# Will this change to a Trainium2 kernel pass its check?

The kernel runs 3 model parts in a row (whispe, codegen350, persimmon) on the 8 cores of one Trainium2 chip. It is written with Tile and Bass and kept as a source tree under src/, which a build step joins into one file. The check builds it, runs it in the instruction-level simulator with the race detector on, and compares the outputs with a reference. The source before the change passes.

## The change

~~~diff
--- a/src/common/attention.py
+++ b/src/common/attention.py
@@ -12,12 +12,13 @@
         return min(2 * b + 2, self.keys // 128) if self.causal else self.keys // 128
     def first(self, b, k):
         return max(0, 128 * k - 256 * b) if self.causal else 0
-def score_half(K, A, r, b, T):
-    S, m = K.sem, K.mem
+def score_half(K, A, r, b, T, banks=None):
+    S, m, banks = K.sem, K.mem, banks or A.score_banks
     q0 = 256 * b + 128 * T
     top = q0 + 128 if A.causal else A.keys
-    out = [m.bank(A.score_banks[h], 2 if A.keys > 512 else 1) for h in range(2)]
-    K.pe.wait_ge(S.mx, 4 * r + 2 * T)
+    out = [m.bank(banks[h], 2 if A.keys > 512 else 1) for h in range(2)]
+    if banks == A.score_banks:
+        K.pe.wait_ge(S.mx, 4 * r + 2 * T)
     spans = [(k, min(top, k + 512)) for k in range(0, top, 512)]
     for k0, k1 in spans:
         for h in range(2):
@@ -29,8 +30,8 @@
         for h in range(2):
             K.pe.matmul(out[h][:, q0:top], lhsT=m.ident[:], rhs=m.mask_qk[:], start=False, stop=True).then_inc(S.sc, 1)
     K.dve.wait_ge(S.sc, 4 * r + 2 * T + 2)
-    n = A.score_banks[1] - A.score_banks[0]
-    both = m.bank(A.score_banks[0], 2 * n).rearrange("q (h k) -> q h k", h=2)[:, :, 0:top]
+    n = banks[1] - banks[0]
+    both = m.bank(banks[0], 2 * n).rearrange("q (h k) -> q h k", h=2)[:, :, 0:top]
     K.dve.tensor_reduce(out=m.mcol[:, r % 2, T::2], in_=both, axis=AX.X, op=ALU.max, negate=True).then_inc(S.mx, 2)
 def maxima_row(K, A, r, b):
     S, m, n = K.sem, K.mem, A.piece0[r]
@@ -51,6 +52,7 @@
     if n >= 2:
         K.pe.wait_ge(S.ex, n - 1)
     diagonal = A.causal and 128 * k >= 256 * b
+    K.pe.matmul(bank[:, 0:256], lhsT=m.ident[:], rhs=m.qn[:, 0:256], start=True, stop=True)
     for h in range(2):
         at = 256 * h + f
         ins = K.pe.matmul(bank[:, at : 256 * h + 256], lhsT=m.ka[:, h, 128 * k : 128 * k + 128], rhs=m.qa[:, h, 256 * b + f : 256 * b + 256], start=True, stop=not diagonal)
--- a/src/common/vectors.py
+++ b/src/common/vectors.py
@@ -1,16 +1,14 @@
 from src.common.kit import BF, rows_of
 def quad_tables(K):
     S, m = K.sem, K.mem
-    K.pe.wait_ge(S.qe, 9)
     for a in range(4):
-        K.pe.matmul(m.bank(4 + a)[:, 0:256], lhsT=m.spread[rows_of(a)][0:4], rhs=m.vecq[rows_of(a)][0:4], start=True, stop=True).then_inc(S.tp4, 1)
+        K.pe.matmul(m.bank(a)[:, 0:256], lhsT=m.spread[rows_of(a)][0:4], rhs=m.vecq[rows_of(a)][0:4], start=True, stop=True).then_inc(S.tp4, 1)
     for a in (0, 2):
         K.act.wait_ge(S.tp4, a + 2)
-        K.act.copy(out=m.tableq[:, a : a + 2, :], in_=m.bank(4 + a, 2).rearrange("p (a c) -> p a c", a=2)[:, :, 0:256]).then_inc(S.tq4, 1)
+        K.act.copy(out=m.tableq[:, a : a + 2, :], in_=m.bank(a, 2).rearrange("p (a c) -> p a c", a=2)[:, :, 0:256]).then_inc(S.tq4, 1)
 def later_vectors(K):
     S, m = K.sem, K.mem
     out = m.bank(7).bitcast(BF)
-    K.pe.wait_ge(S.tq4, 2)
     for v in range(4):
         part = m.vecb[:, v:256:2] if v < 2 else m.vecb[:, 128 * (v - 2) : 128 * (v - 1)]
         ins = K.pe.transpose(out[:, 32 * v : 32 * v + 24], part, m.ident[0:24, 0:24])
--- a/src/schedule.py
+++ b/src/schedule.py
@@ -25,7 +25,9 @@
 def whispe_heads(K):
     A = first.HEADS
     K.act.preload_act_table_set("exp_and_others")
-    consts.warm(K, 44, 6)
+    vectors.quad_tables(K)
+    consts.warm(K, 36, 6)
+    K.pe.wait_ge(K.sem.tq4, 2)
     stats(K, 0)
     for i in (0, 1):
         norm_in.normalize(K, i)
@@ -50,15 +52,14 @@
     keep(K, 2)
     exchange.hello(K)
     tables.widen(K)
-    vectors.quad_tables(K)
     K.pe.wait_ge(K.sem.hev, 20)
     K.pe.wait_ge(K.sem.hevv, 4)
-    for T in range(2):
-        attention.score_half(K, A, 0, 0, T)
-        K.pe.wait_ge(K.sem.tq4, 2)
-        consts.warm(K, (12, 20)[T], 6)
+    attention.score_half(K, A, 0, 0, 0)
+    K.pe.wait_ge(K.sem.qe, 9)
+    consts.warm(K, 8, 4)
+    attention.score_half(K, A, 0, 0, 1, banks=(4, 6))
+    attention.maxima_row(K, A, 0, 0)
     vectors.later_vectors(K)
-    attention.maxima_row(K, A, 0, 0)
     tables.turn(K)
     K.pe.wait_ge(K.sem.aug, 12)
 def stats(K, b):
@@ -69,21 +70,23 @@
         qkv.keep(K, b, x)
 def whispe_rounds(K):
     A = first.HEADS
+    ahead = {(0, 0): (1, 0), (0, 3): (1, 1), (0, 5): (2, 0), (1, 2): (2, 1)}
     for b in range(3):
         for k in range(6):
             attention.piece(K, A, b, b, k)
             if k:
                 attention.values(K, A, b, b, k - 1)
-            if b < 2 and k in (1, 3):
-                attention.score_half(K, A, b + 1, b + 1, k // 2)
+            if (b, k) in ahead:
+                r, T = ahead[b, k]
+                attention.score_half(K, A, r, r, T)
             if b == 2 and k == 0:
                 quadnorm.combine(K, 0)
                 oproj.finish(K, 0)
-            if b == 2 and k == 2:
+            if b == 2 and k == 3:
                 quadnorm.turn(K, 0, 0)
-            if b and k == 3:
+            if b and k == 4:
                 oproj.turn(K, b - 1)
-            if b and k == 4:
+            if b and k == 5:
                 oproj.project(K, b - 1)
         if b < 2:
             attention.maxima_row(K, A, b + 1, b + 1)
@@ -92,6 +95,7 @@
             exchange.wait_hello(K)
         oproj.deal_mix(K, b)
     quadnorm.combine(K, 1)
+    consts.warm(K, 16, 0)
 def whispe_ffn(K):
     for m in range(4):
         ffn1.up(K, 0, m)
@@ -111,26 +115,22 @@
         if m == 1:
             quadnorm.turn(K, 2, 2)
     ffn1.down_first(K, 1)
+    pieces1(K, 1)
+    deal1(K, 1)
     out1.add(K, 0)
     norm2.read(K, 0)
-    pieces1(K, 1)
-    deal1(K, 1)
-    quadnorm.combine(K, 3)
-    norm2.finish(K, 0)
     for m in range(4):
         ffn1.up(K, 2, m)
         if m == 1:
-            quadnorm.turn(K, 3, 0)
+            quadnorm.combine(K, 3)
+            norm2.finish(K, 0)
+    ffn1.down_first(K, 2)
+    quadnorm.turn(K, 3, 0)
     out1.add(K, 1)
     norm2.read(K, 1)
-    ffn1.down_first(K, 2)
+    pieces1(K, 2)
     quadnorm.combine(K, 4)
     norm2.finish(K, 1)
-    pieces1(K, 2)
-    quadnorm.turn(K, 4, 1)
-    deal1(K, 2)
-    out1.send(K, 0)
-    out1.send(K, 1)
 def pieces1(K, b):
     for n, T in ffn1.PIECES:
         ffn1.down(K, b, n, T)
@@ -140,6 +140,10 @@
 def codegen(K):
     A = second.HEADS
     heads2(K, 0)
+    quadnorm.turn(K, 4, 1)
+    deal1(K, 2)
+    out1.send(K, 0)
+    out1.send(K, 1)
     ffn2.up(K, 0, 0)
     ffn2.gelu(K, 0, 0)
     heads2(K, 1)
~~~

## Review

The diff moves vectors.quad_tables to the head of whispe_heads, drops its wait on S.qe, and reorders scores, pieces and sends in src/schedule.py. This look reads the schedule before the change: what stands on each side of the moved calls, and what other calls lie between them?

~~~text
$ cat -n src/schedule.py | sed -n '1,80p'
1	from src.codegen350 import config as second
2	from src.codegen350 import ffn as ffn2
3	from src.codegen350 import loads as loads2
4	from src.codegen350 import norm as norm2
5	from src.codegen350 import out as out2
6	from src.codegen350 import qkv as qkv2
7	from src.codegen350 import tables
8	from src.common import attention, consts, exchange, quadnorm, stream, vectors
9	from src.common.exchange import SENT, SHARED
10	from src.persimmon import config as third
11	from src.persimmon import ffn as ffn3
12	from src.persimmon import loads as loads3
13	from src.persimmon import norm as norm3
14	from src.persimmon import out as out3
15	from src.whispe import config as first
16	from src.whispe import ffn as ffn1
17	from src.whispe import loads as loads1
18	from src.whispe import norm_in, oproj, qkv
19	from src.whispe import out as out1
20	def prelude(K):
21	    consts.vectors(K)
22	    consts.units(K)
23	    consts.masks(K)
24	    consts.first_columns(K)
25	def whispe_heads(K):
26	    A = first.HEADS
27	    K.act.preload_act_table_set("exp_and_others")
28	    consts.warm(K, 44, 6)
29	    stats(K, 0)
30	    for i in (0, 1):
31	        norm_in.normalize(K, i)
32	        norm_in.turn(K, i)
33	    consts.warm(K, 12, 6)
34	    stats(K, 1)
35	    norm_in.gain(K, 0)
36	    for i in (2, 3):
37	        norm_in.normalize(K, i)
38	        norm_in.turn(K, i)
39	    stats(K, 2)
40	    qkv.project(K, 0)
41	    norm_in.gain(K, 1)
42	    keep(K, 0)
43	    for i in (4, 5):
44	        norm_in.normalize(K, i)
45	        norm_in.turn(K, i)
46	    qkv.project(K, 1)
47	    norm_in.gain(K, 2)
48	    keep(K, 1)
49	    qkv.project(K, 2)
50	    keep(K, 2)
51	    exchange.hello(K)
52	    tables.widen(K)
53	    vectors.quad_tables(K)
54	    K.pe.wait_ge(K.sem.hev, 20)
55	    K.pe.wait_ge(K.sem.hevv, 4)
56	    for T in range(2):
57	        attention.score_half(K, A, 0, 0, T)
58	        K.pe.wait_ge(K.sem.tq4, 2)
59	        consts.warm(K, (12, 20)[T], 6)
60	    vectors.later_vectors(K)
61	    attention.maxima_row(K, A, 0, 0)
62	    tables.turn(K)
63	    K.pe.wait_ge(K.sem.aug, 12)
64	def stats(K, b):
65	    for i in (2 * b, 2 * b + 1):
66	        norm_in.stats(K, i)
67	def keep(K, b):
68	    for x in range(3):
69	        qkv.keep(K, b, x)
70	def whispe_rounds(K):
71	    A = first.HEADS
72	    for b in range(3):
73	        for k in range(6):
74	            attention.piece(K, A, b, b, k)
75	            if k:
76	                attention.values(K, A, b, b, k - 1)
77	            if b < 2 and k in (1, 3):
78	                attention.score_half(K, A, b + 1, b + 1, k // 2)
79	            if b == 2 and k == 0:
80	                quadnorm.combine(K, 0)
~~~

The schedule showed quad_tables at line 53, after every qkv.project and keep in whispe_heads, and now it would stand before stats and norm_in. Its matmuls move from banks 4 to 7 to banks 0 to 3 without the wait on S.qe. Which lines in src/ use a PSUM bank, name score_banks, or touch S.qe, S.tp4, S.tq4, vecq and spread?

~~~text
$ grep -rnE 'bank\(|_banks|\bqe\b|\btp4\b|\btq4\b|vecq|\bspread\b' src
src/schedule.py:58:        K.pe.wait_ge(K.sem.tq4, 2)
src/common/arena.py:37:    ("vecq", [128, 256], BF), ("spread", [128, 128], BF), ("tableq", [128, 4, 256], BF),
src/common/arena.py:63:    def bank(self, i, n=1):
src/common/consts.py:30:        nc.gpsimd.tensor_copy(out=m.spread[rows][0:4].rearrange("p (j t) -> p j t", j=4), in_=unit)
src/common/consts.py:41:        load(m.vecq[rows_of(a)][0:4], ins[n].rearrange("(j c) -> j c", j=4))
src/common/consts.py:54:    out = K.mem.bank(7).bitcast(BF)
src/common/consts.py:61:        K.pe.matmul(K.mem.bank(bank)[:, 0:128], lhsT=K.mem.ident[:], rhs=K.mem.ident[:], start=True, stop=True)
src/common/vectors.py:4:    K.pe.wait_ge(S.qe, 9)
src/common/vectors.py:6:        K.pe.matmul(m.bank(4 + a)[:, 0:256], lhsT=m.spread[rows_of(a)][0:4], rhs=m.vecq[rows_of(a)][0:4], start=True, stop=True).then_inc(S.tp4, 1)
src/common/vectors.py:8:        K.act.wait_ge(S.tp4, a + 2)
src/common/vectors.py:9:        K.act.copy(out=m.tableq[:, a : a + 2, :], in_=m.bank(4 + a, 2).rearrange("p (a c) -> p a c", a=2)[:, :, 0:256]).then_inc(S.tq4, 1)
src/common/vectors.py:12:    out = m.bank(7).bitcast(BF)
src/common/vectors.py:13:    K.pe.wait_ge(S.tq4, 2)
src/common/fold.py:4:    S, m, out = K.sem, K.mem, K.mem.bank(6)[:, 0:256]
src/common/fold.py:19:    K.dve.tensor_tensor(out=m.y[:, f, :], in0=m.bank(6)[:, 0:256], in1=residual, op=ALU.add).then_inc(S.yq, 1)
src/common/quadnorm.py:4:def chain_bank(K, q):
src/common/quadnorm.py:5:    return K.mem.bank(7 if q < 3 else 6)
src/common/quadnorm.py:16:    K.pe.matmul(chain_bank(K, q)[:, 256:258], lhsT=m.quad[:].rearrange("k j t -> k (j t)"), rhs=m.mv[:, q, :], start=True, stop=True).then_inc(S.cmo, 1)
src/common/quadnorm.py:19:    mom = chain_bank(K, q)[:, 256:258]
src/common/quadnorm.py:39:    out = chain_bank(K, q).bitcast(BF)[:, 640:896]
src/common/attention.py:9:    score_banks: tuple
src/common/attention.py:19:    out = [m.bank(A.score_banks[h], 2 if A.keys > 512 else 1) for h in range(2)]
src/common/attention.py:32:    n = A.score_banks[1] - A.score_banks[0]
src/common/attention.py:33:    both = m.bank(A.score_banks[0], 2 * n).rearrange("q (h k) -> q h k", h=2)[:, :, 0:top]
src/common/attention.py:37:    out = m.bank(4 + n % 2).bitcast(BF)[64:65, 0:512]
src/common/attention.py:48:    bank = m.bank(4 + n % 2)
src/common/attention.py:67:    bank = m.bank(A.mix_bank)
src/common/attention.py:84:    rows = m.bank(A.mix_bank)[:, 0:260].rearrange("q (g c) -> q g c", g=4)
src/common/ffn.py:4:    return K.mem.bank(t % 4 // 2)[:, 256 * (t % 2) : 256 * (t % 2) + 256]
src/common/ffn.py:22:            K.mem.bank(2 + d % 4), lhsT=l[:, 128 * T : 128 * T + 128], rhs=r[:, 512 * n : 512 * n + 512],
src/common/ffn.py:33:    (K.act.copy if T == 0 else K.dve.tensor_copy)(out=dst, in_=K.mem.bank(2 + d % 4)).then_inc((S.ea, S.ev)[T], 1)
src/common/sems.py:4:    q qe aug
src/common/sems.py:10:    col colv tab tp4 tq4
src/whispe/config.py:4:HEADS = Attention(keys=768, causal=False, piece0={0: 0, 1: 6, 2: 12}, score_banks=(0, 2), mix_bank=6)
src/whispe/norm_in.py:23:    return K.mem.bank(2 * (b % 2), 2).bitcast(BF).rearrange("p (c t) -> p c t", c=8)
src/whispe/qkv.py:6:    return K.mem.bank(4 + b % 2)
src/whispe/qkv.py:8:    return K.mem.bank(6 + b % 2)[:, 0:256]
src/whispe/qkv.py:12:        K.pe.wait_ge(S.qe, 3)
src/whispe/qkv.py:31:        K.act.copy(out=m.v[:, 2 * b : 2 * b + 2, :, 0:64], in_=bank_v(K, b).rearrange("p (T h c) -> p T h c", T=2, h=2)).then_inc(S.qe, 1)
src/whispe/qkv.py:39:    K.act.activation(out=out, in_=src, func=ACT.Identity, bias=bias).then_inc(S.qe, 1)
(54 lines in all)
~~~

The grep gave 40 of 54 matching lines, so that list is not complete; it shows vecq loaded at src/common/consts.py:41, spread written on gpsimd at line 30 and a second bank-7 user at line 54. Do those writes carry a wait that reaches the tensor engine, and which banks does warm write?

~~~text
$ cat -n src/common/consts.py | sed -n '1,66p'
1	from src.common.kit import ALU, AX, BF, F32, row, rows_of
2	def units(K):
3	    nc, m = K.nc, K.mem
4	    nc.gpsimd.memset(m.ident[:], 1.0)
5	    nc.gpsimd.affine_select(out=m.ident[:], in_=m.ident[:], pattern=[[-1, 128]], compare_op=ALU.is_equal, fill=0.0, base=0, channel_multiplier=1)
6	    nc.vector.memset(m.ones[:], 1.0)
7	    nc.vector.memset(m.half[:], -0.5)
8	    nc.vector.memset(m.sel[:], 0.0)
9	    nc.vector.tensor_reduce(out=m.s16[:], in_=m.ident[:].rearrange("k (r p) -> k p r", r=8), axis=AX.X, op=ALU.add)
10	    for T in range(2):
11	        nc.vector.tensor_copy(out=m.sel[:, T, 16 * T : 16 * T + 16], in_=m.s16[:])
12	    nc.vector.tensor_reduce(out=m.s32[:], in_=m.ident[:].rearrange("k (j t) -> k t j", j=4), axis=AX.X, op=ALU.add)
13	    for j in range(4):
14	        nc.vector.tensor_scalar(out=m.quad[:, j, :], in0=m.s32[:], scalar1=0.25, scalar2=None, op0=ALU.mult)
15	def masks(K):
16	    nc, m = K.nc, K.mem
17	    for mask, sign in ((m.mask_qk, 1), (m.mask_kq, -1)):
18	        nc.gpsimd.memset(mask[:], 0.0)
19	        nc.gpsimd.affine_select(out=mask[:], in_=mask[:], pattern=[[-sign, 128]], compare_op=ALU.is_ge, fill=-1e30, base=0, channel_multiplier=sign)
20	    pairs, unit = (t[:].rearrange("k (i e) -> k i e", e=2) for t in (m.swap, m.ident))
21	    nc.vector.tensor_scalar(out=pairs[:, :, 0], in0=unit[:, :, 1], scalar1=-1.0, scalar2=None, op0=ALU.mult)
22	    nc.vector.tensor_copy(out=pairs[:, :, 1], in_=unit[:, :, 0])
23	    for t, eng in ((m.ka, nc.gpsimd), (m.qa, nc.vector)):
24	        eng.memset(t[64:128].rearrange("p h t -> p (h t)").bitcast(F32), 0.0)
25	    nc.gpsimd.memset(m.ka[64:65, :, :], 1.0)
26	    nc.gpsimd.memset(m.v[:, :, :, 64:65], 1.0)
27	    for a in range(4):
28	        rows = rows_of(a)
29	        unit = m.ident[rows, 32 * a : 32 * a + 4][0:4].unsqueeze(2).broadcast_to([4, 4, 32])
30	        nc.gpsimd.tensor_copy(out=m.spread[rows][0:4].rearrange("p (j t) -> p j t", j=4), in_=unit)
31	def vectors(K):
32	    nc, m, ins = K.nc, K.mem, K.ins
33	    w = lambda n: ins["whispe_" + n]
34	    load = lambda dst, src: nc.scalar.dma_start(out=dst, in_=src)
35	    for at, n in ((0, "g_a"), (4, "b_a")):
36	        load(m.veca[at : at + 4, :], w(n).rearrange("(j c) -> j c", j=4))
37	    load(m.veca[8:9, 0:128], row(w("b_q")))
38	    load(m.veca[8:9, 128:256], row(w("b_k")))
39	    load(m.bv1[:], row(w("b_v")))
40	    for a, n in enumerate(("whispe_g_m", "whispe_b_m", "codegen350_g_a", "codegen350_b_a")):
41	        load(m.vecq[rows_of(a)][0:4], ins[n].rearrange("(j c) -> j c", j=4))
42	    at = 0
43	    for n in ("whispe_b_up", "codegen350_b_up", "persimmon_b_up", "persimmon_g_m", "persimmon_b_m"):
44	        src = ins[n].rearrange("(r c) -> r c", c=256)
45	        load(m.vecb[at : at + src.shape[0]], src)
46	        at += src.shape[0]
47	    for t, n in ((m.rcos, "cos"), (m.rsin, "sin")):
48	        load(t[:], ins["codegen350_" + n].rearrange("(i p) f -> p i f", p=128))
49	    load(m.bo1[:], row(w("b_o")))
50	    load(m.bd12[0:1], row(w("b_down")))
51	    load(m.bd12[32:33], row(ins["codegen350_b_down"]))
52	def first_columns(K):
53	    nc, m = K.nc, K.mem
54	    out = K.mem.bank(7).bitcast(BF)
55	    for v in range(4):
56	        part = m.veca[:, v:256:2] if v < 2 else m.veca[:, 128 * (v - 2) : 128 * (v - 1)]
57	        nc.tensor.transpose(out[:, 32 * v : 32 * v + 9], part, m.ident[0:9, 0:9])
58	    nc.vector.tensor_copy(out=m.cola[:], in_=out[:, 0:128].rearrange("p (v r) -> p v r", v=4)[:, :, 0:9])
59	def warm(K, n, bank):
60	    for _ in range(n):
61	        K.pe.matmul(K.mem.bank(bank)[:, 0:128], lhsT=K.mem.ident[:], rhs=K.mem.ident[:], start=True, stop=True)
~~~

The diff edits both score_half and piece. This look reads src/common/attention.py: which engine waits come before the score matmuls, and what do the waits in piece, values and maxima_row cover?

~~~text
$ cat -n src/common/attention.py | sed -n '1,80p'
1	from dataclasses import dataclass
2	from src.common.kit import ACT, ALU, AX, BF, block, heads
3	SCALE = 0.125
4	@dataclass(frozen=True)
5	class Attention:
6	    keys: int
7	    causal: bool
8	    piece0: dict
9	    score_banks: tuple
10	    mix_bank: int
11	    def chunks(self, b):
12	        return min(2 * b + 2, self.keys // 128) if self.causal else self.keys // 128
13	    def first(self, b, k):
14	        return max(0, 128 * k - 256 * b) if self.causal else 0
15	def score_half(K, A, r, b, T):
16	    S, m = K.sem, K.mem
17	    q0 = 256 * b + 128 * T
18	    top = q0 + 128 if A.causal else A.keys
19	    out = [m.bank(A.score_banks[h], 2 if A.keys > 512 else 1) for h in range(2)]
20	    K.pe.wait_ge(S.mx, 4 * r + 2 * T)
21	    spans = [(k, min(top, k + 512)) for k in range(0, top, 512)]
22	    for k0, k1 in spans:
23	        for h in range(2):
24	            last = not A.causal and k1 == top
25	            ins = K.pe.matmul(out[h][:, k0:k1], lhsT=m.qn[heads(h), q0 : q0 + 128], rhs=m.kn[heads(h), k0:k1], start=True, stop=not A.causal or k1 < top)
26	            if last:
27	                ins.then_inc(S.sc, 1)
28	    if A.causal:
29	        for h in range(2):
30	            K.pe.matmul(out[h][:, q0:top], lhsT=m.ident[:], rhs=m.mask_qk[:], start=False, stop=True).then_inc(S.sc, 1)
31	    K.dve.wait_ge(S.sc, 4 * r + 2 * T + 2)
32	    n = A.score_banks[1] - A.score_banks[0]
33	    both = m.bank(A.score_banks[0], 2 * n).rearrange("q (h k) -> q h k", h=2)[:, :, 0:top]
34	    K.dve.tensor_reduce(out=m.mcol[:, r % 2, T::2], in_=both, axis=AX.X, op=ALU.max, negate=True).then_inc(S.mx, 2)
35	def maxima_row(K, A, r, b):
36	    S, m, n = K.sem, K.mem, A.piece0[r]
37	    out = m.bank(4 + n % 2).bitcast(BF)[64:65, 0:512]
38	    K.pe.wait_ge(S.mx, 4 * r + 4)
39	    if n >= 2:
40	        K.pe.wait_ge(S.ex, n - 1)
41	    for i in range(4):
42	        ins = K.pe.transpose(out[:, 128 * i : 128 * i + 128], m.mcol[:, r % 2, i : i + 1], m.ident[:])
43	    ins.then_inc(S.mr, 1)
44	    K.act.wait_ge(S.mr, r + 1)
45	    K.act.copy(out=m.qa[64:65, :, block(b)], in_=out.rearrange("o (h q) -> o h q", h=2)).then_inc(S.mq, 1)
46	def piece(K, A, r, b, k):
47	    S, m, n, f = K.sem, K.mem, A.piece0[r] + k, A.first(b, k)
48	    bank = m.bank(4 + n % 2)
49	    if k == 0:
50	        K.pe.wait_ge(S.mq, r + 1)
51	    if n >= 2:
52	        K.pe.wait_ge(S.ex, n - 1)
53	    diagonal = A.causal and 128 * k >= 256 * b
54	    for h in range(2):
55	        at = 256 * h + f
56	        ins = K.pe.matmul(bank[:, at : 256 * h + 256], lhsT=m.ka[:, h, 128 * k : 128 * k + 128], rhs=m.qa[:, h, 256 * b + f : 256 * b + 256], start=True, stop=not diagonal)
57	        if diagonal:
58	            ins = K.pe.matmul(bank[:, at : at + 128], lhsT=m.ident[:], rhs=m.mask_kq[:], start=False, stop=True)
59	    ins.then_inc(S.s2, 1)
60	    K.act.wait_ge(S.s2, n + 1)
61	    if n >= 4:
62	        K.act.wait_ge(S.av, n - 3)
63	    both = bank.rearrange("k (h q) -> k h q", h=2)
64	    K.act.activation(out=m.pT[:, n % 4, :, f:256], in_=both[:, :, f:256], func=ACT.Exp, scale=SCALE).then_inc(S.ex, 1)
65	def values(K, A, r, b, k):
66	    S, m, n = K.sem, K.mem, A.piece0[r] + k
67	    bank = m.bank(A.mix_bank)
68	    K.pe.wait_ge(S.ex, n + 1)
69	    if k == 0 and r:
70	        K.pe.wait_ge(S.mix, r)
71	        if r == 4:
72	            K.pe.wait_ge(S.mg, 4)
73	    for T in range(2):
74	        if A.causal and 128 * k >= 256 * b + 128 * (T + 1):
75	            continue
76	        for h in range(2):
77	            ins = K.pe.matmul(
78	                bank[:, 65 * (2 * T + h) : 65 * (2 * T + h) + 65], lhsT=m.pT[:, n % 4, h, 128 * T : 128 * T + 128], rhs=m.v[:, k, h, :],
79	                start=(k, T, h) == (0, 0, 0), stop=k == A.chunks(b) - 1, skip_group_check=True,
80	            )
~~~

The consts lines carry no explicit wait and warm writes columns 0 to 127 of its bank; score_half reads qn and all of kn behind only the mx wait. The bank grep named src/whispe/qkv.py:31 and 39 as S.qe increments. The first score now stands ahead of the S.qe wait: which copies fill qn and kn, and with which semaphores?

~~~text
$ cat -n src/whispe/qkv.py | sed -n '1,50p'
1	from src.common.kit import ACT, block, halves_first, heads
2	from src.common.stream import landed
3	from src.whispe.config import load
4	from src.whispe.norm_in import wait_chunk
5	def bank_qk(K, b):
6	    return K.mem.bank(4 + b % 2)
7	def bank_v(K, b):
8	    return K.mem.bank(6 + b % 2)[:, 0:256]
9	def project(K, b):
10	    S, m, o = K.sem, K.mem, bank_qk(K, b)
11	    if b == 2:
12	        K.pe.wait_ge(S.qe, 3)
13	    for x, (w, name) in enumerate(((m.wq1, "wq"), (m.wk1, "wk"))):
14	        K.pe.wait_ge(*landed(K, load(name)))
15	        for c in range(8):
16	            if x == 0:
17	                wait_chunk(K, b, c)
18	            ins = K.pe.matmul(o[:, 256 * x : 256 * x + 256], lhsT=w[:, c, :], rhs=m.h1[:, c, block(b)], start=c == 0, stop=c == 7)
19	        ins.then_inc(S.q, 1)
20	    K.pe.wait_ge(*landed(K, load("wv")))
21	    for T in range(2):
22	        out, at = bank_v(K, b)[:, 128 * T : 128 * T + 128], 256 * b + 128 * T
23	        K.pe.matmul(out, lhsT=m.ones[0:1, 0:128], rhs=m.bv1[:], start=True, stop=False)
24	        for c in range(8):
25	            ins = K.pe.matmul(out, lhsT=m.h1[:, c, at : at + 128], rhs=m.wv1[:, c, :], start=False, stop=c == 7)
26	    ins.then_inc(S.q, 1)
27	def keep(K, b, x):
28	    S, m = K.sem, K.mem
29	    K.act.wait_ge(S.q, 3 * b + max(x + 1, 2))
30	    if x == 2:
31	        K.act.copy(out=m.v[:, 2 * b : 2 * b + 2, :, 0:64], in_=bank_v(K, b).rearrange("p (T h c) -> p T h c", T=2, h=2)).then_inc(S.qe, 1)
32	        return
33	    dst, apart = ((m.qn, m.qa), (m.kn, m.ka))[x]
34	    bias = m.cola[:, 2 + x, 8:9]
35	    out = dst[:, block(b)]
36	    src = bank_qk(K, b)[:, 256 * x : 256 * x + 256]
37	    if x == 0:
38	        out, src = halves_first(out), src.rearrange("q (s T p) -> q s T p", s=8, T=2)
39	    K.act.activation(out=out, in_=src, func=ACT.Identity, bias=bias).then_inc(S.qe, 1)
40	    if b == 0:
41	        K.pool.wait_ge(S.pw1, 6)
42	    K.pool.wait_ge(S.qe, 3 * b + x + 1)
43	    for h in range(2):
44	        K.pool.tensor_copy(out=apart[0:64, h, block(b)], in_=dst[heads(h), block(b)]).then_inc(S.aug, 1)
~~~

S.qe counts three ACT copies per block, so kn of block 2 is written by the eighth, and the first score would read it with the waits for S.hev and S.hevv just ahead of it and an earlier one for S.qe 3. Which engines and instructions increment S.hev and S.hevv, and who else waits on S.qe, S.aug or S.q in src/?

~~~text
$ grep -rnE '\bhevv?\b|S\.qe\b|sem\.qe\b|S\.aug\b|\.hev' src
src/schedule.py:54:    K.pe.wait_ge(K.sem.hev, 20)
src/schedule.py:55:    K.pe.wait_ge(K.sem.hevv, 4)
src/common/vectors.py:4:    K.pe.wait_ge(S.qe, 9)
src/common/sems.py:3:    st pw1 nrm tr hev hevv
src/whispe/norm_in.py:28:        K.pe.wait_ge(S.hev, 8)
src/whispe/norm_in.py:44:            K.dve.tensor_scalar(out=out, in0=src, scalar1=g, scalar2=bias, op0=ALU.mult, op1=ALU.add).then_inc(S.hevv, 1)
src/whispe/norm_in.py:46:            K.act.activation(out=out, in_=src, func=ACT.Identity, scale=g, bias=bias).then_inc(S.hev, 1)
src/whispe/norm_in.py:49:        K.pe.wait_ge(K.sem.hev, 8 * b + c + 1)
src/whispe/norm_in.py:51:        K.pe.wait_ge(K.sem.hevv, c - 3)
src/whispe/norm_in.py:53:        K.pe.wait_ge(K.sem.hev, 16 + c + 1)
src/whispe/qkv.py:12:        K.pe.wait_ge(S.qe, 3)
src/whispe/qkv.py:31:        K.act.copy(out=m.v[:, 2 * b : 2 * b + 2, :, 0:64], in_=bank_v(K, b).rearrange("p (T h c) -> p T h c", T=2, h=2)).then_inc(S.qe, 1)
src/whispe/qkv.py:39:    K.act.activation(out=out, in_=src, func=ACT.Identity, bias=bias).then_inc(S.qe, 1)
src/whispe/qkv.py:42:    K.pool.wait_ge(S.qe, 3 * b + x + 1)
src/whispe/qkv.py:44:        K.pool.tensor_copy(out=apart[0:64, h, block(b)], in_=dst[heads(h), block(b)]).then_inc(S.aug, 1)
src/codegen350/tables.py:5:    K.pool.wait_ge(S.aug, AUG0)
src/codegen350/qkv.py:39:        K.pool.wait_ge(S.aug, AUG0 + 4)
src/codegen350/qkv.py:55:            K.pool.tensor_copy(out=dst[0:64, h, block(b)], in_=src[heads(h), block(b)]).then_inc(S.aug, 1)
src/codegen350/qkv.py:70:    K.pe.wait_ge(S.aug, AUG0 + 8)
~~~

The bank grep named src/whispe/norm_in.py:23 as a user of banks 0 to 3. This look reads norm_in: who reads those banks, on which engine, with which semaphore, and at which point before the first score?

~~~text
$ cat -n src/whispe/norm_in.py | sed -n '1,60p'
1	from src.common.kit import ACT, ALU, BF, EPS, block
2	from src.common.stream import landed
3	from src.whispe.config import load
4	def stats(K, i):
5	    S, m = K.sem, K.mem
6	    st, mv, rstd = m.stat1[:, i], m.mv1[:, i, :], m.rstd1[:, i : i + 1]
7	    K.dve.wait_ge(*landed(K, load(f"x{i}")))
8	    for g in range(2):
9	        ins = K.dve.bn_stats(out=st[:, g, :], in_=m.x[:, i, 512 * g : 512 * g + 512])
10	    ins.then_inc(S.dv, 1)
11	    K.dve.wait_ge(S.dv, 2 * i + 1)
12	    K.dve.bn_aggr(out=mv, in_=st.rearrange("p g s -> p (g s)")).then_inc(S.dv, 1)
13	    K.dve.wait_ge(S.dv, 2 * i + 2)
14	    K.dve.tensor_scalar(out=rstd, in0=mv[:, 1:2], scalar1=EPS, scalar2=None, op0=ALU.add).then_inc(S.st, 1)
15	    K.pool.wait_ge(S.st, i + 1)
16	    K.pool.tensor_tensor(out=rstd, in0=rstd, in1=m.half[:], op=ALU.pow).then_inc(S.pw1, 1)
17	def normalize(K, i):
18	    S, m = K.sem, K.mem
19	    K.dve.wait_ge(S.pw1, i + 1)
20	    x = m.x[:, i, :]
21	    K.dve.tensor_scalar(out=x, in0=x, scalar1=m.mv1[:, i, 0:1], scalar2=m.rstd1[:, i : i + 1], op0=ALU.subtract, op1=ALU.mult).then_inc(S.nrm, 1)
22	def turned(K, b):
23	    return K.mem.bank(2 * (b % 2), 2).bitcast(BF).rearrange("p (c t) -> p c t", c=8)
24	def turn(K, i):
25	    S, m, b = K.sem, K.mem, i // 2
26	    K.pe.wait_ge(S.nrm, i + 1)
27	    if b == 2 and i % 2 == 0:
28	        K.pe.wait_ge(S.hev, 8)
29	    for c in range(8):
30	        j, u = divmod(c, 2)
31	        at = 128 * (i % 2)
32	        ins = K.pe.transpose(turned(K, b)[:, c, at : at + 128], m.x[:, i, 256 * j + u : 256 * (j + 1) : 2], m.ident[:])
33	    ins.then_inc(S.tr, 1)
34	def gain(K, b):
35	    S, m = K.sem, K.mem
36	    engines = (K.act,) if b < 2 else (K.act, K.dve)
37	    for eng in engines:
38	        eng.wait_ge(S.tr, 2 * b + 2)
39	    for c in range(8):
40	        j, u = divmod(c, 2)
41	        g, bias = m.cola[:, u, j : j + 1], m.cola[:, u, 4 + j : 5 + j]
42	        out, src = m.h1[:, c, block(b)], turned(K, b)[:, c, :]
43	        if b == 2 and c >= 4:
44	            K.dve.tensor_scalar(out=out, in0=src, scalar1=g, scalar2=bias, op0=ALU.mult, op1=ALU.add).then_inc(S.hevv, 1)
45	        else:
46	            K.act.activation(out=out, in_=src, func=ACT.Identity, scale=g, bias=bias).then_inc(S.hev, 1)
47	def wait_chunk(K, b, c):
48	    if b < 2:
49	        K.pe.wait_ge(K.sem.hev, 8 * b + c + 1)
50	    elif c >= 4:
51	        K.pe.wait_ge(K.sem.hevv, c - 3)
52	    else:
53	        K.pe.wait_ge(K.sem.hev, 16 + c + 1)
~~~

S.hev reaches 20 at gain of block 2, which src/schedule.py:47 puts on the ACT queue before keep of blocks 1 and 2; neither S.hev nor S.hevv covers kn of blocks 1 and 2. Does any tensor-engine wait stand in exchange.hello or tables.widen, called at lines 51 and 52, and what waits does src/ give that engine elsewhere?

~~~text
$ grep -rnE 'def (hello|widen|turn|later_vectors)|pe\.wait_ge' src
src/schedule.py:54:    K.pe.wait_ge(K.sem.hev, 20)
src/schedule.py:55:    K.pe.wait_ge(K.sem.hevv, 4)
src/schedule.py:58:        K.pe.wait_ge(K.sem.tq4, 2)
src/schedule.py:63:    K.pe.wait_ge(K.sem.aug, 12)
src/common/vectors.py:4:    K.pe.wait_ge(S.qe, 9)
src/common/vectors.py:10:def later_vectors(K):
src/common/vectors.py:13:    K.pe.wait_ge(S.tq4, 2)
src/common/fold.py:6:        K.pe.wait_ge(S.yq, f)
src/common/fold.py:7:        K.pe.wait_ge(S.hs, f + 3 if f < 3 else f + 2)
src/common/fold.py:11:        K.pe.wait_ge(S.r_p[f][n], HERE)
src/common/quadnorm.py:15:    K.pe.wait_ge(S.cmb, q + 1)
src/common/quadnorm.py:37:def turn(K, q, slot):
src/common/quadnorm.py:40:    K.pe.wait_ge(S.hq, q + 1)
src/common/attention.py:20:    K.pe.wait_ge(S.mx, 4 * r + 2 * T)
src/common/attention.py:38:    K.pe.wait_ge(S.mx, 4 * r + 4)
src/common/attention.py:40:        K.pe.wait_ge(S.ex, n - 1)
src/common/attention.py:50:        K.pe.wait_ge(S.mq, r + 1)
src/common/attention.py:52:        K.pe.wait_ge(S.ex, n - 1)
src/common/attention.py:68:    K.pe.wait_ge(S.ex, n + 1)
src/common/attention.py:70:        K.pe.wait_ge(S.mix, r)
src/common/attention.py:72:            K.pe.wait_ge(S.mg, 4)
src/common/ffn.py:8:        K.pe.wait_ge(S.ge, t - 2)
src/common/ffn.py:19:        K.pe.wait_ge((S.ea, S.ev)[T], e - 1)
src/common/exchange.py:3:def hello(K):
src/whispe/norm_in.py:22:def turned(K, b):
src/whispe/norm_in.py:24:def turn(K, i):
src/whispe/norm_in.py:26:    K.pe.wait_ge(S.nrm, i + 1)
src/whispe/norm_in.py:28:        K.pe.wait_ge(S.hev, 8)
src/whispe/norm_in.py:49:        K.pe.wait_ge(K.sem.hev, 8 * b + c + 1)
src/whispe/norm_in.py:51:        K.pe.wait_ge(K.sem.hevv, c - 3)
src/whispe/norm_in.py:53:        K.pe.wait_ge(K.sem.hev, 16 + c + 1)
src/whispe/ffn.py:7:        K.pe.wait_ge(*quadnorm.arrived(K, b))
src/whispe/ffn.py:9:            K.pe.wait_ge(*landed(K, load("wu0")))
src/whispe/ffn.py:10:            K.pe.wait_ge(*landed(K, load("wu1")))
src/whispe/ffn.py:22:    K.pe.wait_ge(S.ge, 4 * b + 2)
src/whispe/ffn.py:24:        K.pe.wait_ge(*landed(K, load("wd0")))
src/whispe/ffn.py:30:        K.pe.wait_ge(S.ge, 4 * b + 4)
src/whispe/ffn.py:32:            K.pe.wait_ge(*landed(K, load("wd1")))
src/whispe/qkv.py:12:        K.pe.wait_ge(S.qe, 3)
src/whispe/qkv.py:14:        K.pe.wait_ge(*landed(K, load(name)))
(85 lines in all)
~~~

The other risk is quad_tables at the head, reading vecq and spread from src/common/consts.py. Where does src/main.py, or another file, call prelude and whispe_heads, and what barrier or drain stands between them?

~~~text
$ grep -rnE 'prelude|whispe_heads|barrier|drain|TileContext|tile_critical|class Kit|self\.pe\b|pe=' src
src/schedule.py:20:def prelude(K):
src/schedule.py:25:def whispe_heads(K):
src/schedule.py:239:    prelude(K)
src/schedule.py:241:    with K.tc.tile_critical(name="layers", done=done):
src/schedule.py:243:        whispe_heads(K)
src/common/kit.py:6:class Kit:
src/common/kit.py:10:        self.pe, self.act, self.dve, self.pool, self.sp = nc.tensor, nc.scalar, nc.vector, nc.gpsimd, nc.sync
src/common/exchange.py:4:    K.pool.remote_sem_update_broadcast(K.sem.hello, K.sem.sent, bir_kernel_barrier=CORES)
~~~

The pe waits of src/common/exchange.py printed as none, but the list was cut at 40 of 85, so src/codegen350/tables.py stayed unseen. The S.aug grep had named line 5 of that file. Does widen put any wait on the tensor engine, and what does tables.turn wait for?

~~~text
$ cat -n src/codegen350/tables.py | sed -n '1,50p'
1	from src.codegen350.config import AUG0
2	from src.common.kit import BF
3	def widen(K):
4	    S, m = K.sem, K.mem
5	    K.pool.wait_ge(S.aug, AUG0)
6	    for x, raw in enumerate((m.rcos, m.rsin)):
7	        K.pool.memset(m.wide[:, x], 1.0 - x).then_inc(S.t2, 1)
8	        K.pool.wait_ge(S.t2, x + 1)
9	        for h in range(2):
10	            for e in range(2):
11	                ins = K.pool.tensor_copy(out=m.wide[:, x, :, 64 * h + e : 64 * h + 32 : 2], in_=raw[:])
12	    ins.then_inc(S.t2, 1)
13	def turn(K):
14	    S, m = K.sem, K.mem
15	    out = m.bank(7).bitcast(BF)
16	    K.pe.wait_ge(S.t2, 3)
17	    K.pe.wait_ge(S.colv, 1)
18	    for x in range(2):
19	        for i in range(4):
20	            at = 512 * x + 128 * i
21	            ins = K.pe.transpose(out[:, at : at + 128], m.wide[:, x, i, :], m.ident[:])
22	    ins.then_inc(S.tab, 1)
23	    K.dve.wait_ge(S.tab, 1)
24	    for x, table in enumerate((m.cos, m.sin)):
25	        ins = K.dve.tensor_copy(out=table[:], in_=out[:, 512 * x : 512 * x + 512])
26	    ins.then_inc(S.colv, 1)
~~~

The grep put prelude at src/schedule.py:239 and the layers block under tile_critical at 241. What stands between the two calls, is vecq handed over there, and what do lines 205 to 260 run in order?

~~~text
$ cat -n src/schedule.py | sed -n '205,262p'
205	    K.sp.wait_ge(K.sem.r_h[5], exchange.HERE)
206	    landed_rows(K, K.sp, (0, 1, 2), K.sem.got0)
207	    landed_rows(K, K.pool, (3, 4), K.sem.got1)
208	    for n in range(4):
209	        for T in range(2):
210	            ffn3.down_first(K, n, T)
211	            if n and T:
212	                out3.add(K, n - 1)
213	                out3.send(K, n - 1)
214	            if n >= 2 and T:
215	                out3.landed_on(K, K.dve, n - 2)
216	            ffn3.down(K, n, T)
217	    out3.add(K, 3)
218	    out3.send(K, 3)
219	def landed_rows(K, eng, folds, got):
220	    for f in folds:
221	        eng.wait_ge(K.sem.r_y[f], SHARED)
222	    eng.nop().then_inc(got, 1)
223	def finish(K):
224	    S = K.sem
225	    K.pool.wait_ge(S.sent, 23 * SENT)
226	    K.pool.wait_ge(S.sent_p0, 6 * SENT)
227	    K.pool.wait_ge(S.sent_p1, 4 * SENT)
228	    out3.landed_on(K, K.dve, 2)
229	    out3.landed_on(K, K.act, 3)
230	    K.pool.nop().then_inc(S.fin, 1)
231	    K.act.nop().then_inc(S.fin, 1)
232	def weights(K):
233	    stream.stream(K, 0, loads1.first_loads(K))
234	    stream.stream(K, first.load("wo0"), loads1.loads(K))
235	    stream.stream(K, second.load("wq"), loads2.loads(K))
236	    stream.stream(K, third.load("wu0"), loads3.loads(K))
237	def layers(K):
238	    S, m = K.sem, K.mem
239	    prelude(K)
240	    done = {(S.got0, 1): [K.y0[:, :]], (S.got1, 1): [K.y1[:, :]], **{(S.got2[n], 1): [K.y2[n][:, :]] for n in range(4)}, (S.fin, 2): [*(t[:] for t in m.placed), m.psum[:]]}
241	    with K.tc.tile_critical(name="layers", done=done):
242	        weights(K)
243	        whispe_heads(K)
244	        whispe_rounds(K)
245	        whispe_ffn(K)
246	        codegen(K)
247	        persimmon(K)
248	        finish(K)
249	    K.sp.dma_start(out=K.outs[0][:, :], in_=K.y0[:, :])
250	    K.sp.dma_start(out=K.outs[1][:, :], in_=K.y1[:, :])
251	    for n in range(4):
252	        K.sp.dma_start(out=K.outs[2][:, 512 * n : 512 * n + 512], in_=K.y2[n][:, :])
~~~

tables.widen puts all its lines on K.pool, so src/codegen350/tables.py:5 does not hold the tensor engine; lines 239 to 243 put prelude before the critical block that holds whispe_heads. The diff moves deal1, out1.send and turn past heads2. What stood around those calls, and what does heads2 call?

~~~text
$ cat -n src/schedule.py | sed -n '80,159p'
80	                quadnorm.combine(K, 0)
81	                oproj.finish(K, 0)
82	            if b == 2 and k == 2:
83	                quadnorm.turn(K, 0, 0)
84	            if b and k == 3:
85	                oproj.turn(K, b - 1)
86	            if b and k == 4:
87	                oproj.project(K, b - 1)
88	        if b < 2:
89	            attention.maxima_row(K, A, b + 1, b + 1)
90	        attention.values(K, A, b, b, 5)
91	        if b == 0:
92	            exchange.wait_hello(K)
93	        oproj.deal_mix(K, b)
94	    quadnorm.combine(K, 1)
95	def whispe_ffn(K):
96	    for m in range(4):
97	        ffn1.up(K, 0, m)
98	        if m == 1:
99	            oproj.finish(K, 1)
100	        if m == 2:
101	            quadnorm.turn(K, 1, 1)
102	    oproj.turn(K, 2)
103	    ffn1.down_first(K, 0)
104	    oproj.project(K, 2)
105	    pieces1(K, 0)
106	    deal1(K, 0)
107	    quadnorm.combine(K, 2)
108	    oproj.finish(K, 2)
109	    for m in range(4):
110	        ffn1.up(K, 1, m)
111	        if m == 1:
112	            quadnorm.turn(K, 2, 2)
113	    ffn1.down_first(K, 1)
114	    out1.add(K, 0)
115	    norm2.read(K, 0)
116	    pieces1(K, 1)
117	    deal1(K, 1)
118	    quadnorm.combine(K, 3)
119	    norm2.finish(K, 0)
120	    for m in range(4):
121	        ffn1.up(K, 2, m)
122	        if m == 1:
123	            quadnorm.turn(K, 3, 0)
124	    out1.add(K, 1)
125	    norm2.read(K, 1)
126	    ffn1.down_first(K, 2)
127	    quadnorm.combine(K, 4)
128	    norm2.finish(K, 1)
129	    pieces1(K, 2)
130	    quadnorm.turn(K, 4, 1)
131	    deal1(K, 2)
132	    out1.send(K, 0)
133	    out1.send(K, 1)
134	def pieces1(K, b):
135	    for n, T in ffn1.PIECES:
136	        ffn1.down(K, b, n, T)
137	def deal1(K, b):
138	    for n in range(2):
139	        ffn1.deal(K, b, n)
140	def codegen(K):
141	    A = second.HEADS
142	    heads2(K, 0)
143	    ffn2.up(K, 0, 0)
144	    ffn2.gelu(K, 0, 0)
145	    heads2(K, 1)
146	    for pair in range(2):
147	        ffn2.up(K, 1, pair)
148	        ffn2.gelu(K, 1, pair)
149	    K.act.preload_act_table_set("exp_and_others")
150	    qkv2.wait_heads(K)
151	    attention.score_half(K, A, 3, 1, 0)
152	    ffn2.up(K, 0, 1)
153	    attention.score_half(K, A, 3, 1, 1)
154	    out1.add(K, 2)
155	    attention.maxima_row(K, A, 3, 1)
156	    for k in range(4):
157	        attention.piece(K, A, 3, 1, k)
158	        if k:
159	            attention.values(K, A, 3, 1, k - 1)
~~~

The lines showed oproj.deal_mix and project calls in order and heads2 at line 142 next to the moved turn, deal1 and sends; they did not show the body of heads2, so banks and blocking there stay open. With the wait of 9 gone from the path to the first score, does the run report the unordered read of kn?

## Verdict

1. The change moves quad_tables to the head, to banks 0 to 3, drops its wait for S.qe 9, and places such a wait after score_half(0,0,0).
2. Before: vectors.py:4 held the tensor engine until nine ACT copies were done, ahead of both scores.
3. Now the first score follows S.hev 20 and S.hevv 4 (schedule.py:54-55). These count norm_in.gain (norm_in.py:44,46), which writes h1. gain of block 2 stands on ACT before keep of blocks 1 and 2 (schedule.py:47-50).
4. score_half reads kn columns 0 to 767 (attention.py:25) behind S.mx 0. kn is written by ACT (qkv.py:39), blocks 0, 1 and 2 at S.qe 2, 5 and 8. The earlier tensor-engine wait reaches 3 (qkv.py:12). widen waits on Pool. Blocks 1 and 2 are read unordered: this fires.
5. Second score, banks 4 to 7: S.qe 9 covers the qkv copies; maxima_row waits for S.mx 4 (attention.py:38) before reusing bank 4, and later_vectors follows it. Closed.
6. Banks 0 to 3: the new tq4 wait precedes norm_in.turn. Closed. mcol slots follow tensor-engine order. Closed.
7. Open: vecq at the head (prelude precedes the critical block, handover unread), tableq's placement, oproj and heads2 banks, the moved sends, qn in later pieces. Each weighs less than step 4. A late copy could instead show as a bad read; a data race is likelier.

Forecast: data race.

## The check

~~~text
tile_stack_whispe_codegen350_persimmon.py: 32 modules, 1302 lines
E   concourse.bass_interp.WorkerRaceCondition: Worker process crashed during simulation: 1 (exit code 1), 2 (exit code 1), 3 (exit code 1), 4 (exit code 1), 5 (exit code 1), 6 (exit code 1), 7 (exit code 1), 8 (exit code 1)
E   Worker 1 raised bass_rust.RaceCondition: Single-core race (core 0)
E   READ(timed_kernel/kn_145) without proper synchronization with prior op WRITE(timed_kernel/kn_145) which is Activation instruction #46, but this READ is only synchronized with Activation instructions through #44.
E   Prior Instruction I-697 : ACT Activation wait:S[q]>=5 out=[dt.bfloat16@timed_kernel/kn_145_set+256:[[768, 128], [1, 256]]] in=[dt.float32@banks_set+2816:[[4096, 128], [1, 256]], dt.float32@timed_kernel/cola_131_set+35:[[36, 128], [1, 1]], 1, 0] func=ActivationFunctionType.Identity  update:S[qe]++1 layer=timed_kernel
E   Current Instruction I-778 :  PE Matmult wait:S[mx]>=0 out=[dt.float32@banks_set:[[4096, 128], [1, 512]]] in=[dt.bfloat16@timed_kernel/kn_145_set:[[768, 64], [1, 512]], dt.bfloat16@timed_kernel/qn_144_set:[[768, 64], [1, 128]]] start_tensor_calc=True stop_tensor_calc=True tile_size=(64, 128) tile_position=(0, 0)  layer=timed_kernel
E   Prior WRITE AP: PhysicalAccessPattern(ap=[[768, 128], [1, 256]], offset=256, dtype=dt.bfloat16, dynamic_ap_info=None, memref='timed_kernel/kn_145', memsetref='timed_kernel/kn_145_set', shape_register=None, bass_ap=None)
E   Current READ AP: PhysicalAccessPattern(ap=[[768, 64], [1, 512]], offset=0, dtype=dt.bfloat16, dynamic_ap_info=None, memref='timed_kernel/kn_145', memsetref='timed_kernel/kn_145_set', shape_register=None, bass_ap=None)
E   Shadow view of prior WRITE:373
E   Shadow view of current READ:409
E   Prior Instruction Traceback:
E     File "test_sim_stack_whispe_codegen350_persimmon.py", line 1161, in test_tile_stack_whispe_codegen350_persimmon
E       _rtest()
E     File "test_sim_stack_whispe_codegen350_persimmon.py", line 867, in test_tile_stack_whispe_codegen350_persimmon
E       _ret = tile_stack_whispe_codegen350_persimmon_kernel(tc, ins, outs)
E     File "src/main.py:23, in tile_stack_whispe_codegen350_persimmon_kernel
E       schedule__layers(K)
E     File "src/schedule.py:247, in schedule__layers
E       schedule__whispe_heads(K)
E     File "src/schedule.py:50, in schedule__whispe_heads
E       schedule__keep(K, 1)
E     File "src/schedule.py:70, in schedule__keep
E       whispe_qkv__keep(K, b, x)
E     File "src/whispe/qkv.py:39, in whispe_qkv__keep
E       K.act.activation(out=out, in_=src, func=common_kit__ACT.Identity, bias=bias).then_inc(S.qe, 1)
E   Current Instruction Traceback:
E     File "test_sim_stack_whispe_codegen350_persimmon.py", line 1161, in test_tile_stack_whispe_codegen350_persimmon
E       _rtest()
E     File "test_sim_stack_whispe_codegen350_persimmon.py", line 867, in test_tile_stack_whispe_codegen350_persimmon
E       _ret = tile_stack_whispe_codegen350_persimmon_kernel(tc, ins, outs)
E     File "src/main.py:23, in tile_stack_whispe_codegen350_persimmon_kernel
E       schedule__layers(K)
E     File "src/schedule.py:247, in schedule__layers
E       schedule__whispe_heads(K)
E     File "src/schedule.py:57, in schedule__whispe_heads
E       common_attention__score_half(K, A, 0, 0, 0)
E     File "src/common/attention.py:26, in common_attention__score_half
E       ins = K.pe.matmul(out[h][:, k0:k1], lhsT=m.qn[common_kit__heads(h), q0 : q0 + 128], rhs=m.kn[common_kit__heads(h), k0:k1], start=True, stop=not A.causal or k1 < top)
E   caused by RuntimeError: in instruction I-778: OpDebugInfo(OpDebugInfoData { op_name: None, tensorizer_id: None, filename: Some("tile_stack_whispe_codegen350_persimmon.py"), lineno: Some(174), bass_funcname: Some("common_attention__score_half"), kernel_name: Some("test_tile_stack_whispe_codegen350_persimmon:timed_kernel"), 
E   (The other workers' errors are in this exception's `raised`, and on stderr.)
1 failed
~~~

## Finding the cause

The run answered with a RaceCondition: a read of kn in score_half, synchronized with Activation instructions through 44, against the write of block 1 at instruction 46 from schedule.py:50. This look reads the changed schedule around that call: which lines stand between the last keep and the first score, and where does the S.qe wait lie?

~~~text
$ cat -n src/schedule.py | sed -n '25,98p'
25	def whispe_heads(K):
26	    A = first.HEADS
27	    K.act.preload_act_table_set("exp_and_others")
28	    vectors.quad_tables(K)
29	    consts.warm(K, 36, 6)
30	    K.pe.wait_ge(K.sem.tq4, 2)
31	    stats(K, 0)
32	    for i in (0, 1):
33	        norm_in.normalize(K, i)
34	        norm_in.turn(K, i)
35	    consts.warm(K, 12, 6)
36	    stats(K, 1)
37	    norm_in.gain(K, 0)
38	    for i in (2, 3):
39	        norm_in.normalize(K, i)
40	        norm_in.turn(K, i)
41	    stats(K, 2)
42	    qkv.project(K, 0)
43	    norm_in.gain(K, 1)
44	    keep(K, 0)
45	    for i in (4, 5):
46	        norm_in.normalize(K, i)
47	        norm_in.turn(K, i)
48	    qkv.project(K, 1)
49	    norm_in.gain(K, 2)
50	    keep(K, 1)
51	    qkv.project(K, 2)
52	    keep(K, 2)
53	    exchange.hello(K)
54	    tables.widen(K)
55	    K.pe.wait_ge(K.sem.hev, 20)
56	    K.pe.wait_ge(K.sem.hevv, 4)
57	    attention.score_half(K, A, 0, 0, 0)
58	    K.pe.wait_ge(K.sem.qe, 9)
59	    consts.warm(K, 8, 4)
60	    attention.score_half(K, A, 0, 0, 1, banks=(4, 6))
61	    attention.maxima_row(K, A, 0, 0)
62	    vectors.later_vectors(K)
63	    tables.turn(K)
64	    K.pe.wait_ge(K.sem.aug, 12)
65	def stats(K, b):
66	    for i in (2 * b, 2 * b + 1):
67	        norm_in.stats(K, i)
68	def keep(K, b):
69	    for x in range(3):
70	        qkv.keep(K, b, x)
71	def whispe_rounds(K):
72	    A = first.HEADS
73	    ahead = {(0, 0): (1, 0), (0, 3): (1, 1), (0, 5): (2, 0), (1, 2): (2, 1)}
74	    for b in range(3):
75	        for k in range(6):
76	            attention.piece(K, A, b, b, k)
77	            if k:
78	                attention.values(K, A, b, b, k - 1)
79	            if (b, k) in ahead:
80	                r, T = ahead[b, k]
81	                attention.score_half(K, A, r, r, T)
82	            if b == 2 and k == 0:
83	                quadnorm.combine(K, 0)
84	                oproj.finish(K, 0)
85	            if b == 2 and k == 3:
86	                quadnorm.turn(K, 0, 0)
87	            if b and k == 4:
88	                oproj.turn(K, b - 1)
89	            if b and k == 5:
90	                oproj.project(K, b - 1)
91	        if b < 2:
92	            attention.maxima_row(K, A, b + 1, b + 1)
93	        attention.values(K, A, b, b, 5)
94	        if b == 0:
95	            exchange.wait_hello(K)
96	        oproj.deal_mix(K, b)
97	    quadnorm.combine(K, 1)
98	    consts.warm(K, 16, 0)
~~~

The diff shifts oproj.turn, oproj.project and the score calls against each other, and whispe/oproj is imported at src/schedule.py:18. Which banks do turn and project write, and which waits guard those banks against the scores in banks 0 to 3?

~~~text
$ cat -n src/whispe/oproj.py | sed -n '1,70p'
1	from src.common import quadnorm
2	from src.common.attention import mix
3	from src.common.exchange import HERE, deal_tokens
4	from src.common.kit import ALU, BF, quarter, rows_of
5	from src.common.stream import landed
6	from src.whispe.config import HEADS, load
7	def deal_mix(K, b):
8	    S, m = K.sem, K.mem
9	    mix(K, HEADS, b, b)
10	    K.pool.wait_ge(S.mix, b + 1)
11	    deal_tokens(K, m.mixg[:, b], m.mix[:, b], S.r_mix[b])
12	def turn(K, b):
13	    S, m = K.sem, K.mem
14	    out = m.bank(7).bitcast(BF)[:, 640:896]
15	    if b:
16	        K.pe.wait_ge(S.hs, b)
17	    else:
18	        K.pe.wait_ge(S.colv, 2)
19	    K.pe.wait_ge(S.r_mix[b], HERE)
20	    for s in range(8):
21	        ins = K.pe.transpose(out[:, 32 * s : 32 * s + 32], m.mixg[:, b, s, :], m.ident[0:32, 0:32])
22	    ins.then_inc(S.mt, 1)
23	    K.dve.wait_ge(S.mt, b + 1)
24	    K.dve.tensor_copy(out=m.mixgT[:, b % 2], in_=out.rearrange("p (s t) -> p s t", s=8)).then_inc(S.mg, 1)
25	def project(K, b):
26	    S, m, out = K.sem, K.mem, K.mem.bank(7)[:, 0:256]
27	    if b == 0:
28	        for j in range(4):
29	            K.dve.wait_ge(*landed(K, load(f"xq{j}")))
30	    K.pe.wait_ge(S.mg, b + 1)
31	    for j in range(4):
32	        K.pe.matmul(out[rows_of(j)], lhsT=m.ones[0:1, 0:32], rhs=m.bo1[0:1, quarter(j)], start=True, stop=False)
33	    for s in range(8):
34	        if b == 0 and s % 2 == 0:
35	            K.pe.wait_ge(*landed(K, load(f"wo{s // 2}")))
36	        for j in range(4):
37	            ins = K.pe.matmul(out[rows_of(j)], lhsT=m.mixgT[:, b % 2, s, :], rhs=m.wo1[:, s, quarter(j)], start=False, stop=s == 7)
38	    ins.then_inc(S.zp, 1)
39	    K.dve.wait_ge(S.zp, b + 1)
40	    K.dve.tensor_tensor(out=m.z[:, b, :], in0=out, in1=m.xq[:, b, :], op=ALU.add).then_inc(S.zc, 1)
41	    K.dve.wait_ge(S.zc, b + 1)
42	    quadnorm.read(K, b, m.z[:, b, :])
43	def finish(K, b):
44	    m = K.mem
45	    if b == 0:
46	        K.dve.wait_ge(K.sem.tq4, 2)
47	    quadnorm.finish(K, b, m.z[:, b, :], m.tableq[:, 0, :], m.tableq[:, 1, :])
~~~

The first score at src/schedule.py:57 stands one line before the S.qe wait at 58, and src/whispe/oproj.py keeps turn and project in bank 7, away from the scores in banks 0 to 3. With ACT adding one to S.qe per copy, does a wait for 8 before line 57 make the check pass?

The race detector names I-778, a PE matmul of score_half (src/common/attention.py:26) called at src/schedule.py:57, reading kn columns 0 to 511, against I-697, the ACT activation of src/whispe/qkv.py:39 from schedule.py:50 that writes kn block 1. The tensor engine is ordered only through ACT instruction 44, while that write is 46. ACT runs gain of block 2, which brings S.hev to 20, before keep of blocks 1 and 2. S.qe counts q, k, v per block, so kn block 1 lands at 5 and block 2 at 8; project of block 2 waited for 3. The change removed the wait for S.qe 9 from quad_tables and put its replacement at schedule.py:58, after the first score.

~~~diff
--- a/src/schedule.py
+++ b/src/schedule.py
@@ -54,6 +54,7 @@
     tables.widen(K)
     K.pe.wait_ge(K.sem.hev, 20)
     K.pe.wait_ge(K.sem.hevv, 4)
+    K.pe.wait_ge(K.sem.qe, 8)
     attention.score_half(K, A, 0, 0, 0)
     K.pe.wait_ge(K.sem.qe, 9)
     consts.warm(K, 8, 4)
~~~

The race on kn should go, because S.qe 8 covers the ACT copies of q and k of all three blocks, and the wait of 9 still guards banks 4 to 7 for the second score. A pass is likely; the reordered codegen350 part, not fully read, could still show another fault.

~~~text
tile_stack_whispe_codegen350_persimmon.py: 32 modules, 1303 lines
Relative error of output 0 in the simulator: 3.332e-03
Relative error of output 1 in the simulator: 4.742e-03
Relative error of output 2 in the simulator: 5.638e-03
1 passed
~~~

## Why

The change removed the tensor engine's wait for S.qe 9 from quad_tables in src/common/vectors.py and put one in src/schedule.py after the first score_half. That score's matmuls (src/common/attention.py:26 in the run) read kn of all three blocks, written on ACT at src/whispe/qkv.py:39. S.hev 20 and S.hevv 4 count writes of h1 in norm_in.gain, and ACT runs gain of block 2 before keep of blocks 1 and 2. The run raised RaceCondition on kn, naming the write of block 1; the printed error does not name block 2's. Adding only a wait for S.qe 8 before that score made the check pass; no run tried a lower count.

In these runs, the first score held with a tensor-engine wait for S.qe 9 or 8 ahead of it, and failed where the highest such wait ahead of it was 3.

Read before the verdict: src/schedule.py:1-80, src/common/consts.py:1-66, src/common/attention.py:1-80, src/whispe/qkv.py:1-50, src/whispe/norm_in.py:1-60, src/codegen350/tables.py:1-50, src/schedule.py:205-262, src/schedule.py:80-159.
